# Will this change to a Trainium2 kernel pass its check?

The kernel runs 3 model parts in a row (bertb, ebf, cerebras) on the 8 cores of one Trainium2 chip. It is written with Tile and Bass and kept as a source tree under src/, which a build step joins into one file. The check builds it, runs it in the instruction-level simulator with the race detector on, and compares the outputs with a reference. The source before the change passes.

## The change

~~~diff
--- a/src/bertb/load.py
+++ b/src/bertb/load.py
@@ -10,8 +10,13 @@
 def projections(p):
     for name in ("k", "q", "v"):
         w, src = p.new("bertb.w" + name), p.ins["bertb_w_" + name][:, :].rearrange("(c k) n -> k c n", k=PARTS)
-        p.sp.dma_start(out=w[:, :, 0:64], in_=src[:, :, bass.ds(p.pid * 64, 64)])
-        p.sp.dma_start(out=w[:, :, 64:128], in_=src[:, :, bass.ds(p.pair * 64 + 512, 64)])
+        p.queue.dma_start(out=w[:, :, 0:64], in_=src[:, :, bass.ds(p.pid * 64, 64)])
+        p.queue.dma_start(out=w[:, :, 64:128], in_=src[:, :, bass.ds(p.pair * 64 + 512, 64)])
+def output_projection(p):
+    wo, src = p.new("bertb.wo"), p.ins["bertb_w_o"]
+    p.sp.dma_start(out=wo[0:64, :, :], in_=src[0:512, :].rearrange("(r d) n -> d r n", d=64))
+    for odd in range(2):
+        p.sp.dma_start(out=wo[64:128, odd::2, :], in_=src[512:768, :].rearrange("(r d) n -> d r n", d=64))
 def residuals(p):
     for part, lo in ((MAIN, SPLIT), (HEAD, 0)):
         p.sp.dma_start(out=p.new("bertb.x_" + part.name)[:], in_=p.ins["bertb_x"][bass.ds(p.pid * part.rows + lo, part.rows), :])
--- a/src/bertb/mix.py
+++ b/src/bertb/mix.py
@@ -5,12 +5,12 @@
     return exchange.Round(p, [p.new("bertb.mixT_" + part.name)[:] for part in (MAIN, HEAD)]).open()
 def send(p, r, part):
     r.all_to_all(p.get("bertb.stage_" + part.name)[:], "R p (S t) -> S p R t", t=part.rows)
-def project(p, bank, stream, part, wide):
+def project(p, bank, part, wide):
     name, n, mixT = part.name, part.rows, p.get("bertb.mixT_" + part.name)
     ps = wide.next([1024], parts=n)
     terms = [(p.get("ident")[:n, :n], p.get("bertb.x_" + name)[:]), bank.term(p, "b_o", n)]
-    wo = [stream.take(f"bertb.wo{i}") for i in range(2)]
-    rows(p, ps, terms + [(mixT[:, r, :], wo[r // 4][:, r % 4, :]) for r in range(8)], D)
+    wo = p.get("bertb.wo")
+    rows(p, ps, terms + [(mixT[:, r, :], wo[:, r, :]) for r in range(8)], D)
     return ps
 def normal(p, part, ps):
     norm.normal_rows(p, p.new("bertb.z_" + part.name), ps, part.rows)
--- a/src/bertb/plan.py
+++ b/src/bertb/plan.py
@@ -25,17 +25,9 @@
     for name in ("b_o", "b_down", "g_m", "b_m"):
         bank.add(name, "bertb_" + name, 0, D)
     return bank
-def wo_source(half):
-    def source(p):
-        src, r0 = p.ins["bertb_w_o"], 4 * half
-        out = [((slice(0, 64), slice(None), slice(None)), src[r0 * 64 : (r0 + 4) * 64, :].rearrange("(r d) n -> d r n", d=64))]
-        shared = src[512 + r0 * 32 : 512 + r0 * 32 + 128, :].rearrange("(r d) n -> d r n", d=64)
-        return out + [((slice(64, 128), slice(odd, 4, 2), slice(None)), shared) for odd in range(2)]
-    return source
 def loads():
-    out = [Load(f"bertb.wo{i}", [4, D], wo_source(i)) for i in range(2)]
-    out += [Load("bertb.up", [KC * FF], packed_source("bertb_w_up", 4), slots=4)]
-    return out + [Load(f"bertb.down{i}", [KC, D], rows_source("bertb_w_down", i * KC, KC)) for i in range(4)]
+    up = Load("bertb.up", [KC * FF], packed_source("bertb_w_up", 4), slots=4)
+    return [up] + [Load(f"bertb.down{i}", [KC, D], rows_source("bertb_w_down", i * KC, KC)) for i in range(4)]
 def bufs():
     b = []
     def add(key, free, first, last, dtype=BF16, **kw):
@@ -46,6 +38,7 @@
         add(name, [KC, 128], "b.load", "b.qkv")
     for name in ("qT", "kA", "kB"):
         add(name, [TOKENS], "b.load", "b.attn")
+    add("wo", [8, D], "b.load", "b.mix")
     add("qB", [TOKENS // 2], "b.qkv", "b.attn")
     add("v", [QT, 128], "b.qkv", "b.attn")
     add("p", [TOKENS], "b.attn", "b.attn", slots=3)
--- a/src/cerebras/attention.py
+++ b/src/cerebras/attention.py
@@ -5,17 +5,24 @@
 def emit(p, cols, ring):
     qT, kT, v, stage = (p.get("cerebras.qT"), p.get("cerebras.kT"), p.get("cerebras.v"), p.new("cerebras.stage"))
     causal, shared = p.get("cerebras.causal"), p.get("cerebras.causal_b")
-    units = [(qT[:, 0, t * PARTS : (t + 1) * PARTS], 0, causal[:, t, :], [(4 * t, None)]) for t in range(QT)]
-    units.append((p.get("cerebras.qB")[:], 1, shared[:], [(0, constants.EVEN), (4, constants.ODD)]))
-    for q, head, mask, places in units:
-        s, probs, pT, scratch, mix = (ring.next([TOKENS]), p.new("cerebras.p"), p.new("cerebras.pT"), p.new("cerebras.s"), p.new("cerebras.mix"))
-        p.pe.matmul(s[:], lhsT=q, rhs=kT[:, head, :], start=True, stop=True)
-        total = exp_rows_biased(p, probs[:], s[:], mask, scratch[:], PARTS, scratch[:])
-        transpose_probs(p, ring, probs, pT[:], PARTS, PARTS, range(QT), "dve")
-        o = ring.next([PARTS])
+    units = [(p.get("cerebras.qB")[:], 1, shared[:], [(0, constants.EVEN), (4, constants.ODD)])]
+    units += [(qT[:, 0, t * PARTS : (t + 1) * PARTS], 0, causal[:, t, :], [(4 * t, None)]) for t in range(QT)]
+    probs, totals, scores = ([], [], [])
+    for q, head, mask, _ in units:
+        scores.append(ring.next([TOKENS]))
+        p.pe.matmul(scores[-1][:], lhsT=q, rhs=kT[:, head, :], start=True, stop=True)
+    for (q, head, mask, _), s in zip(units, scores):
+        probs.append(p.new("cerebras.p"))
+        totals.append(exp_rows_biased(p, probs[-1][:], s[:], mask, PARTS))
+    outs = []
+    for (q, head, mask, _), x in zip(units, probs):
+        pT, o = p.new("cerebras.pT"), ring.next([PARTS])
+        transpose_probs(p, ring, x, pT[:], PARTS, PARTS, range(QT), "dve")
         weighted_rows(p, o[:], lambda i: pT[:, i, :], lambda i: v[:, i, head * 128 : (head + 1) * 128], QT)
+        outs.append(o)
+    for (q, head, mask, places), o, total in zip(units, outs, totals):
+        mix, oT = p.new("cerebras.mix"), ring.next([PARTS], BF16)
         p.dve.tensor_scalar(out=mix[:], in0=o[:], scalar1=inverse(p, total, PARTS), scalar2=None, op0=ALU.mult)
-        oT = ring.next([PARTS], BF16)
         p.pe.transpose(oT[:], mix[:], p.get("ident")[:])
         for at, keep in places:
             put(p, stage[:, at : at + 4, head, :], oT[:].rearrange("p (s t) -> p s t", t=OWN), cols.col(p, f"v{head}"), keep)
--- a/src/cerebras/plan.py
+++ b/src/cerebras/plan.py
@@ -65,7 +65,6 @@
         add(name, [2, TOKENS], "qkv", "attn")
     add("qB", [PARTS], "qkv", "attn")
     add("v", [QT, 256], "qkv", "attn")
-    add("s", [TOKENS], "attn", "attn", F32, slots=3)
     add("p", [TOKENS], "attn", "attn", slots=3)
     add("pT", [QT, PARTS], "attn", "attn", slots=3)
     add("mix", [PARTS], "attn", "attn", slots=3)
--- a/src/common/constants.py
+++ b/src/common/constants.py
@@ -28,7 +28,7 @@
     p.pool.memset(p.new("neg_half")[:], -0.5)
 def load_masks(p):
     table = p.nc.inline_tensor(mask_table(), name="core_masks")
-    p.sp.dma_start(out=p.new("masks")[:], in_=table[bass.ds(p.pid, 1), :, :].rearrange("a p c -> (a p) c"))
+    p.queue.dma_start(out=p.new("masks")[:], in_=table[bass.ds(p.pid, 1), :, :].rearrange("a p c -> (a p) c"))
 def mask(p, column, lo=0, hi=PARTS, n=1):
     return p.get("masks")[lo:hi, column : column + n]
 
--- a/src/common/program.py
+++ b/src/common/program.py
@@ -6,9 +6,9 @@
         self.flip = 0
     def stage(self, name):
         self.arena.now = name
-    def read_index(self):
-        self.pid = self.sp.partition_id()
-        self.pair = self.nc.s_assert_within(self.pid >> 1, 0, 3)
+    def read_index(self, engine):
+        pid = engine.partition_id()
+        self.pid, self.pair, self.queue = pid, self.nc.s_assert_within(pid >> 1, 0, 3), engine
     def evac_engine(self):
         self.flip ^= 1
         return "dve" if self.flip else "act"
--- a/src/common/softmax.py
+++ b/src/common/softmax.py
@@ -1,9 +1,9 @@
 from src.common.types import ALU, AF, BF16, F32, PARTS
-def exp_rows_biased(p, probs, scores, bias, scratch, rows, flat):
+def exp_rows_biased(p, probs, scores, bias, rows):
     top = p.small.tile([PARTS, 1], F32, name="top")
-    p.dve.tensor_tensor_reduce(out=scratch, in0=scores, in1=bias, op0=ALU.add, op1=ALU.min, scale=-1.0, scalar=1e30, accum_out=top[:rows, :])
+    p.dve.tensor_tensor_reduce(out=scores, in0=scores, in1=bias, op0=ALU.add, op1=ALU.min, scale=-1.0, scalar=1e30, accum_out=top[:rows, :])
     total = p.small.tile([PARTS, 1], F32, name="total")
-    p.act.activation(probs, flat, AF.Exp, bias=top[:rows, :], scale=-1.0, accum_out=total[:rows, :])
+    p.act.activation(probs, scores, AF.Exp, bias=top[:rows, :], scale=-1.0, accum_out=total[:rows, :])
     return total[:rows, :]
 def inverse(p, total, rows):
     inv = p.small.tile([PARTS, 1], F32, name="inv")
--- /dev/null
+++ b/src/common/warm.py
@@ -0,0 +1,5 @@
+def warm(p, n, bank):
+    ps, moving = p.arena.banks(bank, [512], name="warm"), p.get("ident")[:].unsqueeze(1).to_broadcast([128, 4, 128])
+    for _ in range(n):
+        p.pe.matmul(ps[:].rearrange("p (a b) -> p a b", a=4), lhsT=p.get("ident")[:], rhs=moving, start=True, stop=True)
+
--- a/src/ebf/attention.py
+++ b/src/ebf/attention.py
@@ -22,10 +22,10 @@
     c, pos = h // 2, stream.take(f"ebf.pos{h // 6}")
     q, k_all = p.get("ebf.qO" if h % 2 else "ebf.qE"), p.get("ebf.k_all")[:].rearrange("p r (c t) -> p r c t", t=OWN)
     halves = lambda x: x.rearrange("p (i t) -> p i t", i=2)
-    s, probs, scratch = ring.next([2, 512], parts=COLS), p.new("ebf.p"), p.new("ebf.s")
+    s, probs = ring.next([2, 512], parts=COLS), p.new("ebf.p")
     for i in range(2):
         p.pe.matmul(s[:, i, :HALF], lhsT=q[:, c, :], rhs=k_all[:, 4 * i : 4 * i + 4, c, :], start=True, stop=True)
-    total = exp_rows_biased(p, probs[:], s[:, :, :HALF], halves(pos[:, h % 6, :]), halves(scratch[:]), COLS, scratch[:])
+    total = exp_rows_biased(p, halves(probs[:]), s[:, :, :HALF], halves(pos[:, h % 6, :]), COLS)
     if h % 6 == 5:
         stream.done(f"ebf.pos{h // 6}")
     return probs, total
--- a/src/ebf/plan.py
+++ b/src/ebf/plan.py
@@ -22,8 +22,8 @@
 def loads():
     out = [Load("ebf." + key, [KC * D], packed_source("ebf_w_" + key[1])) for key in ("wk", "wv", "wq")]
     out += [Load(f"ebf.in{2 - i}", [KC, FF], packed_cols_source("ebf_w_in", (1 - i) * FF, FF), slots=2) for i in range(2)]
-    out += [Load(f"ebf.out{i}", [KC, D], rows_source("ebf_w_out", i * KC, KC)) for i in range(2)]
-    out += [Load(f"ebf.pos{i}", [HEADS // 2, TOKENS], position_source(i), parts=COLS) for i in range(2)]
+    pos = [Load(f"ebf.pos{i}", [HEADS // 2, TOKENS], position_source(i), parts=COLS) for i in range(2)]
+    out += pos[:1] + [Load(f"ebf.out{i}", [KC, D], rows_source("ebf_w_out", i * KC, KC)) for i in range(2)] + pos[1:]
     half = lambda i: Load(f"ebf.merge{i}", [KC, D], rows_source("ebf_w_merge", i * KC, KC))
     out += [half(1), Load("ebf.wo", [KC * D], packed_source("ebf_w_o")), half(0)]
     out += [Load("ebf.mup", [KC * FF], packed_source("ebf_w_mup", 2), slots=2)]
@@ -41,7 +41,7 @@
         return out + [(rows(HALO + OWN, COLS), view(0, HALO)[:, :, bass.ds(before, TOKENS)])]
     return source
 def taps():
-    cols = Columns("taps", "b.load", "b.qkv", "e.attn")
+    cols = Columns("taps", "b.load", "b.mix", "b.ffn")
     cols.add("taps", TAPS * FC, matrix("ebf_taps"))
     cols.add("merge_taps", MERGE_TAPS * FC, matrix("ebf_merge_taps"))
     return cols
@@ -49,19 +49,19 @@
     b = []
     def add(key, free, first, last, dtype=BF16, **kw):
         b.append(Buf("ebf." + key, free, dtype, first, last, **kw))
-    add("diag", [TAPS * FC, 128], "b.attn", "e.attn")
-    add("merge_diag", [MERGE_TAPS * FC, 128], "b.attn", "e.merge")
+    add("diag", [TAPS * FC, 128], "b.ffn", "e.attn")
+    add("merge_diag", [MERGE_TAPS * FC, 128], "b.ffn", "e.merge")
     add("z", [D], "e.front", "e.front", parts=OWN)
     add("ends", [2, KC, HALO], "e.front", "e.front")
-    add("edges", [8, 2 * KC * HALO], "b.ffn", "e.kv")
+    add("edges", [8, 2 * KC * HALO], "e.front", "e.kv")
     add("pick", [2, KC * HALO, 8], "e.kv", "e.kv", F32)
     add("halo", [2, KC * HALO], "e.kv", "e.kv", F32)
     add("hA", [KC, COLS], "e.front", "e.kv")
     add("hG", [KC, COLS], "e.front", "e.gate")
     add("k_own", [KC, OWN], "e.kv", "e.kv")
     add("v_own", [D], "e.kv", "e.kv", parts=OWN)
-    add("k_all", [8, KC * OWN], "b.ffn", "e.attn")
-    add("v_all", [8, D], "b.ffn", "e.attn", parts=OWN)
+    add("k_all", [8, KC * OWN], "e.front", "e.attn")
+    add("v_all", [8, D], "e.front", "e.attn", parts=OWN)
     add("qE", [KC, COLS], "b.attn", "e.attn")
     add("qO", [KC, COLS], "b.attn", "e.attn")
     add("gate", [FC, COLS], "e.gate", "e.attn")
@@ -70,7 +70,6 @@
     add("gated", [FC, NEAR], "e.attn", "e.attn")
     add("pair", [FC, NEAR], "e.attn", "e.merge")
     add("merged", [FC, OWN], "e.attn", "e.merge")
-    add("s", [TOKENS], "e.attn", "e.attn", F32, parts=COLS, slots=2)
     add("p", [TOKENS], "e.attn", "e.attn", parts=COLS, slots=2)
     add("pT", [8, COLS], "e.attn", "e.attn", parts=OWN, slots=2)
     add("mix", [D], "e.attn", "e.merge", parts=COLS)
--- a/src/schedule.py
+++ b/src/schedule.py
@@ -23,6 +23,8 @@
 from src.common.program import Program
 from src.common.stream import Stream
 from src.common.types import BF16
+from src.common.warm import warm
+from src.common.weave import Filler
 from src.common.weave import run as run_all
 from src.common.weave import weave
 from src.ebf import attention as ebf_attention
@@ -68,27 +70,28 @@
             cerebras(p, stream, cols[2], banks[2], narrow, spreads[1])
 def load(p, stream, cols, banks, taps):
     bertb_load.inputs(p)
-    p.read_index()
+    p.read_index(p.act)
     bertb_load.projections(p)
+    cols[0].load(p, p.act)
+    constants.load_masks(p)
     constants.emit(p)
     bertb_qkv.clear(p)
+    warm(p, 8, 5)
+    bertb_load.output_projection(p)
+    stream.start()
+    p.read_index(p.sp)
     taps.load(p, p.pool)
-    cols[0].load(p, p.sp)
-    constants.load_masks(p)
-    stream.start()
-    bertb_load.residuals(p)
     for b in banks:
         b.emit(p, p.pool)
     cols[1].load(p, p.pool)
     cols[2].load(p, p.sp)
+    bertb_load.residuals(p)
 def bertb(p, stream, cols, bank, taps, narrow, wide):
     p.stage("b.qkv")
     bertb_qkv.emit(p, cols[0], narrow)
-    taps.turn(p, 7)
     p.stage("b.attn")
     r, lanes = bertb_mix.open_round(p), Lanes(p, "bertb")
     ebf_front.clear_queries(p)
-    ebf_front.diagonals(p, taps, "ebf.diag", "taps", TAPS * FC, FC)
     for part in PARTS_HERE:
         p.new("bertb.mix_" + part.name)
         p.new("bertb.stage_" + part.name)
@@ -96,34 +99,36 @@
     bertb_mix.send(p, r, MAIN)
     bertb_mix.send(p, r, HEAD)
     r.close()
-    ebf_front.diagonals(p, taps, "ebf.merge_diag", "merge_taps", MERGE_TAPS * FC, FC)
     p.stage("b.mix")
     bertb_qkv.spread_norm_rows(p, bank, narrow)
-    cols[1].turn(p, 3)
-    cols[2].turn(p, 3)
-    bertb_mix.normal(p, MAIN, bertb_mix.project(p, bank, stream, MAIN, wide))
-    rows = bertb_mix.project(p, bank, stream, HEAD, wide)
-    stream.done("bertb.wo0", "bertb.wo1")
+    for c in (taps, cols[1], cols[2]):
+        c.turn(p, 3)
+    bertb_mix.normal(p, MAIN, bertb_mix.project(p, bank, MAIN, wide))
+    rows = bertb_mix.project(p, bank, HEAD, wide)
     bertb_mix.turn(p, cols[0], MAIN, narrow)
     bertb_mix.normal(p, HEAD, rows)
     p.stage("b.ffn")
+    ebf_front.diagonals(p, taps, "ebf.diag", "taps", TAPS * FC, FC)
     run_all(bertb_ffn.up(p, cols[0], stream, MAIN, narrow))
     bertb_mix.turn(p, cols[0], HEAD, narrow)
+    run_all(bertb_ffn.up(p, cols[0], stream, HEAD, narrow))
+    stream.done("bertb.up")
+    stream.hold()
     run_all(bertb_ffn.down_main(p, bank, stream, wide))
+    ebf_front.diagonals(p, taps, "ebf.merge_diag", "merge_taps", MERGE_TAPS * FC, FC)
 def ebf(p, stream, all_cols, banks, narrow, wide, spread):
     cols, bank = all_cols[1], banks[1]
+    p.stage("e.front")
     y0 = [bertb_out.tensor(p, part) for part in PARTS_HERE]
     r = ebf_kv.open_round(p, bertb_out.places(*y0))
     spread.emit(p, p.nc.inline_tensor(cerebras_tables.average(64), name="average64"))
-    p.stage("e.front")
     ebf_front.normal(p)
-    run_all(bertb_ffn.up(p, all_cols[0], stream, HEAD, narrow))
-    stream.done("bertb.up")
-    stream.hold()
+    head = Filler(bertb_ffn.down_head(p, banks[0], stream, narrow, spread))
+    head.some(22)
     ebf_front.own(p, r, cols, narrow)
     p.stage("e.kv")
     arrived = ebf_kv.emit(p, r, cols, bank, stream, wide, narrow)
-    run_all(bertb_ffn.down_head(p, banks[0], stream, narrow, spread))
+    head.rest()
     stream.done(*(f"bertb.down{i}" for i in range(4)))
     ebf_front.halo(p, cols)
     ebf_gate.queries(p, cols, stream, narrow)
@@ -140,7 +145,6 @@
     cerebras_tables.consts(p)
     ebf_merge.finish(p, cols, stream, BankRing(p.arena, [2, 3, 4, 5], "m"))
     bertb_out.store(p, *y0)
-    stream.hold()
     p.stage("e.mlp")
     ebf_mlp.emit(p, cols, bank, stream, wide, narrow)
 def cerebras(p, stream, cols, bank, narrow, spread):
@@ -148,17 +152,20 @@
     y1_rows = ebf_out.rows(p)
     r = cerebras_front.open_round(p, y1_rows)
     spread.emit(p, p.nc.inline_tensor(cerebras_tables.average(32), name="average32"))
-    stream.resume(cerebras_front.emit(p, r, narrow))
+    cerebras_front.emit(p, r, narrow)
+    warm(p, 20, 7)
     cerebras_front.spread(p, cols)
     p.stage("c.qkv")
+    cerebras_qkv.emit(p, cols, stream, narrow)
     ebf_out.send(p, r)
-    cerebras_qkv.emit(p, cols, stream, narrow)
     cerebras_front.residual(p, y1_rows)
     p.stage("c.attn")
     cerebras_attention.emit(p, cols, narrow)
     cerebras_mix.send(p, r)
+    warm(p, 16, 7)
     p.stage("c.mix")
     cerebras_mix.emit(p, r, cols, bank, stream, narrow, spread)
+    warm(p, 16, 7)
     p.stage("c.ffn")
     ebf_out.store(p, y1_rows)
     cerebras_ffn.emit(p, r, cols, stream, BankRing(p.arena, [0, 1], "f"))
~~~

## Review

The diff moves ebf.k_all, ebf.v_all and ebf.edges from first stage b.ffn to e.front, moves the HEAD up and down work, removes a stream hold and adds warm matmuls on banks 5 and 7. What order of stages, rounds and bank rings does src/schedule.py set before the change?

~~~text
$ cat -n src/schedule.py | sed -n '36,115p'
36	from src.ebf.config import FC, MERGE_TAPS, TAPS
37	STAGES = ["b.load", "b.qkv", "b.attn", "b.mix", "b.ffn", "e.front", "e.kv", "e.gate", "e.attn", "e.merge", "e.mlp"]
38	STAGES += ["c.front", "c.qkv", "c.attn", "c.mix", "c.ffn", "c.out"]
39	ENGINES = {getattr(mybir.EngineType, name) for name in ("PE", "Activation", "DVE", "Pool", "SP")}
40	def hand_over():
41	    return [
42	        Buf("y0.main", [768], BF16, "b.ffn", "e.merge", parts=96),
43	        Buf("y0.head", [384], BF16, "e.kv", "e.merge"),
44	        Buf("y1.own", [768], BF16, "e.mlp", "c.qkv", parts=96),
45	    ]
46	def all_loads():
47	    return bertb_plan.loads() + ebf_plan.loads() + cerebras_plan.loads()
48	def run(tc, ins, outs):
49	    cols = [bertb_plan.columns(), ebf_plan.columns(), cerebras_plan.columns()]
50	    banks = [bertb_plan.row_bank(), ebf_plan.row_bank(), cerebras_plan.row_bank()]
51	    bufs = constants.bufs(STAGES[0], STAGES[-1]) + Stream.bufs(STAGES[0], STAGES[-1]) + hand_over()
52	    bufs += bertb_plan.bufs() + ebf_plan.bufs() + cerebras_plan.bufs()
53	    taps = ebf_plan.taps()
54	    spreads = Blocked("average64", 64, 768, "b.ffn", "e.kv"), Blocked("average32", 32, 1536, "c.front", "c.ffn")
55	    for x in (*cols, *banks, taps, *spreads):
56	        bufs += x.bufs()
57	    arena = Arena(tc, STAGES, bufs)
58	    with tc.sbuf_pool(name="small", bufs=6) as small, tc.sbuf_pool(name="arena", bufs=1) as sbuf, tc.psum_pool(name="banks", bufs=1) as psum:
59	        arena.open(sbuf, psum)
60	        p = Program(tc, ins, outs, arena)
61	        p.small = small
62	        stream = Stream(p, all_loads())
63	        narrow, wide = BankRing(arena, [0, 1, 2, 3], "n"), BankRing(arena, [4, 6], "w")
64	        with tc.manual_schedule(engines=ENGINES):
65	            load(p, stream, cols, banks, taps)
66	            bertb(p, stream, cols, banks[0], taps, narrow, wide)
67	            ebf(p, stream, cols, banks, narrow, wide, spreads[0])
68	            cerebras(p, stream, cols[2], banks[2], narrow, spreads[1])
69	def load(p, stream, cols, banks, taps):
70	    bertb_load.inputs(p)
71	    p.read_index()
72	    bertb_load.projections(p)
73	    constants.emit(p)
74	    bertb_qkv.clear(p)
75	    taps.load(p, p.pool)
76	    cols[0].load(p, p.sp)
77	    constants.load_masks(p)
78	    stream.start()
79	    bertb_load.residuals(p)
80	    for b in banks:
81	        b.emit(p, p.pool)
82	    cols[1].load(p, p.pool)
83	    cols[2].load(p, p.sp)
84	def bertb(p, stream, cols, bank, taps, narrow, wide):
85	    p.stage("b.qkv")
86	    bertb_qkv.emit(p, cols[0], narrow)
87	    taps.turn(p, 7)
88	    p.stage("b.attn")
89	    r, lanes = bertb_mix.open_round(p), Lanes(p, "bertb")
90	    ebf_front.clear_queries(p)
91	    ebf_front.diagonals(p, taps, "ebf.diag", "taps", TAPS * FC, FC)
92	    for part in PARTS_HERE:
93	        p.new("bertb.mix_" + part.name)
94	        p.new("bertb.stage_" + part.name)
95	    bertb_attention.emit(p, cols[0], lanes, bertb_attention.units(MAIN) + bertb_attention.units(HEAD))
96	    bertb_mix.send(p, r, MAIN)
97	    bertb_mix.send(p, r, HEAD)
98	    r.close()
99	    ebf_front.diagonals(p, taps, "ebf.merge_diag", "merge_taps", MERGE_TAPS * FC, FC)
100	    p.stage("b.mix")
101	    bertb_qkv.spread_norm_rows(p, bank, narrow)
102	    cols[1].turn(p, 3)
103	    cols[2].turn(p, 3)
104	    bertb_mix.normal(p, MAIN, bertb_mix.project(p, bank, stream, MAIN, wide))
105	    rows = bertb_mix.project(p, bank, stream, HEAD, wide)
106	    stream.done("bertb.wo0", "bertb.wo1")
107	    bertb_mix.turn(p, cols[0], MAIN, narrow)
108	    bertb_mix.normal(p, HEAD, rows)
109	    p.stage("b.ffn")
110	    run_all(bertb_ffn.up(p, cols[0], stream, MAIN, narrow))
111	    bertb_mix.turn(p, cols[0], HEAD, narrow)
112	    run_all(bertb_ffn.down_main(p, bank, stream, wide))
113	def ebf(p, stream, all_cols, banks, narrow, wide, spread):
114	    cols, bank = all_cols[1], banks[1]
115	    y0 = [bertb_out.tensor(p, part) for part in PARTS_HERE]
~~~

Lines 37-115 of src/schedule.py showed that ebf starts in stage b.ffn, because p.stage("e.front") comes after line 115, and that one Arena serves buffers by stage. The change moves that stage call up. How does src/common/arena.py, named by Arena and p.arena.banks, place buffers and banks?

~~~text
$ cat -n src/common/arena.py | sed -n '1,80p'
1	import random
2	from src.common.types import BANK, F32, PARTS, width
3	SBUF_BYTES = 192 * 1024 - 512
4	class Buf:
5	    def __init__(self, key, free, dtype, first, last, parts=PARTS, slots=1, at=None):
6	        self.key, self.free, self.dtype, self.parts, self.slots, self.at = key, list(free), dtype, parts, slots, at
7	        self.first, self.last = first, last
8	        size = width(dtype)
9	        for n in free:
10	            size *= n
11	        self.slot_bytes = -(-size // 32) * 32
12	        self.bytes = self.slot_bytes * slots
13	class Arena:
14	    def __init__(self, tc, stages, bufs):
15	        self.tc, self.order = tc, {name: i for i, name in enumerate(stages)}
16	        self.bufs, self.turn, self.live, self.now = {}, {}, {}, stages[0]
17	        for b in bufs:
18	            assert b.key not in self.bufs, b.key
19	            self.bufs[b.key] = b
20	        self._place()
21	    def _life(self, b):
22	        return self.order[b.first], self.order[b.last]
23	    def _place(self):
24	        todo = [b for b in self.bufs.values() if b.at is None]
25	        rng, span = random.Random(1), lambda b: self._life(b)[1] - self._life(b)[0] + 1
26	        for attempt in range(400):
27	            wobble = {b.key: rng.uniform(1 - attempt / 400, 1 + attempt / 400) for b in todo}
28	            steps = 2 + attempt % 6
29	            order = sorted(todo, key=lambda b: (-span(b) // steps, -b.bytes * wobble[b.key]))
30	            spot = self._first_fit(order)
31	            if spot:
32	                for b in todo:
33	                    b.at = spot[b.key]
34	                return
35	        load = {s: sum(b.bytes for b in self.bufs.values() if self._life(b)[0] <= i <= self._life(b)[1]) for s, i in self.order.items()}
36	        raise AssertionError(f"no room in {SBUF_BYTES} bytes; bytes in use by stage: {load}")
37	    def _first_fit(self, order):
38	        placed = [(*self._life(b), b.at, b.at + b.bytes) for b in self.bufs.values() if b.at is not None]
39	        spot = {}
40	        for b in order:
41	            s, e = self._life(b)
42	            assert s <= e, b.key
43	            at = 0
44	            for lo, hi in sorted((lo, hi) for first, last, lo, hi in placed if first <= e and s <= last):
45	                if at + b.bytes <= lo:
46	                    break
47	                at = max(at, hi)
48	            if at + b.bytes > SBUF_BYTES:
49	                return None
50	            spot[b.key] = at
51	            placed.append((s, e, at, at + b.bytes))
52	        return spot
53	    def table(self):
54	        rows = sorted((b for b in self.bufs.values() if b.at is not None), key=lambda b: (self._life(b)[0], b.at))
55	        return "\n".join(f"{b.key:24s} {b.at:7d} +{b.bytes:6d} {b.first}..{b.last}" for b in rows)
56	    def open(self, sbuf, psum):
57	        self.sbuf, self.psum = sbuf, psum
58	    def new(self, key):
59	        b = self.bufs[key]
60	        first, last = self._life(b)
61	        assert first <= self.order[self.now] <= last, f"{key} is planned for {b.first}..{b.last}, not for {self.now}"
62	        turn = self.turn[key] = (self.turn.get(key, -1) + 1) % b.slots
63	        name = key.replace(".", "_")
64	        t = self.sbuf.tile([b.parts, *b.free], b.dtype, name=f"{name}_{turn}", offset=b.at + turn * b.slot_bytes)
65	        self.live[key] = t
66	        return t
67	    def get(self, key):
68	        assert self.order[self.now] <= self._life(self.bufs[key])[1], f"{key} is used in {self.now}, after its last stage"
69	        return self.live[key]
70	    def banks(self, bank, free, dtype=F32, parts=PARTS, name="ps"):
71	        size = width(dtype)
72	        for n in free:
73	            size *= n
74	        assert bank * BANK + size <= 8 * BANK, (name, bank, free)
75	        return self.psum.tile([parts, *free], dtype, name=f"{name}_b{bank}", offset=bank * BANK)
76	class BankRing:
77	    def __init__(self, arena, banks, name):
78	        self.arena, self.list, self.name, self.n = arena, list(banks), name, 0
79	    def next(self, free, dtype=F32, parts=PARTS):
80	        bank = self.list[self.n % len(self.list)]
~~~

Lines 21-66 of src/common/arena.py place buffers by first and last stage, so new stages may move addresses, and line 61 asserts a stage window. The change calls up for HEAD in b.ffn and runs down_head partly in e.front, while y0.head starts in e.kv. What does src/bertb/ffn.py allocate and use there, and where does it yield?

~~~text
$ cat -n src/bertb/ffn.py | sed -n '1,60p'
1	from src.bertb.config import D, FC, HEAD, KC, MAIN
2	from src.common import norm
3	from src.common.linear import evac, features, rows_pieces
4	from src.common.types import AF
5	def up(p, cols, stream, part, ring):
6	    name, n = part.name, part.rows
7	    hT, hid = p.get("bertb.hT_" + name), p.new("bertb.hid_" + name)
8	    w = stream.take("bertb.up")[:].rearrange("q (c n) -> q c n", c=KC)
9	    for m in range(FC):
10	        ps = ring.next([n])
11	        features(p, ps[:], lambda k: w[:, k, m * 128 : (m + 1) * 128], lambda k: hT[:, k, :], KC)
12	        evac(p, hid[:, m, :], ps[:], bias=cols.col(p, "b_up", m), func=AF.Gelu_apprx_tanh)
13	        yield
14	def down_main(p, bank, stream, wide):
15	    n, hT, hid = MAIN.rows, p.get("bertb.hT_main"), p.get("bertb.hid_main")
16	    ps, w = wide.next([1024], parts=n), [stream.take(f"bertb.down{i}") for i in range(4)]
17	    terms = [bank.term(p, "b_down", n)] + [(hid[:, k, :], w[k // KC][:, k % KC, :]) for k in range(FC)]
18	    yield from rows_pieces(p, ps, terms, D, residual(p, hT))
19	    mean, rstd = norm.row_stats(p, [ps[:, 0:384], ps[:, 384:768]], n)
20	    gain, bias = p.get("bertb.gain"), p.get("bertb.bias")
21	    norm.normalize_affine(p, p.new("y0.main")[:], ps[:, :D], mean, rstd, gain[:n, :], bias[:n, :], p.new("bertb.t_main")[:])
22	def residual(p, hT):
23	    for c in range(KC):
24	        first = -(-(512 - c) // KC)
25	        for lo, hi in ((0, first), (first, 128)):
26	            yield hT[:, c, :], p.get("ident")[:, lo:hi], slice(KC * lo + c, KC * (hi - 1) + c + 1, KC)
27	def down_head(p, bank, stream, ring, spread):
28	    n, hT, hid = HEAD.rows, p.get("bertb.hT_head"), p.get("bertb.hid_head")
29	    ps, w = ring.next([512]), [stream.take(f"bertb.down{i}") for i in range(4)]
30	    ones, row = bank.term(p, "b_down", n)
31	    terms = [(ones, lambda cols: row[:, cols])]
32	    terms += [(hid[:, k, :], lambda cols, k=k: w[k // KC][:, k % KC, cols]) for k in range(FC)]
33	    out = ps[:, : spread.span]
34	    pieces = spread.rows(p, out, terms)
35	    next(pieces)
36	    for c in range(KC):
37	        per = spread.span // KC
38	        for j in range(spread.blocks):
39	            tile = out[j * n : (j + 1) * n, c :: KC]
40	            p.pe.matmul(tile, lhsT=hT[:, c, :], rhs=p.get("ident")[:, j * per : (j + 1) * per], start=False, stop=False, skip_group_check=True, tile_position=(0, j * n))
41	    yield from pieces
42	    mean, rstd = norm.spread_stats(p, ring, out, p.get(spread.key)[:])
43	    gain, bias, t = p.get("bertb.gain_head"), p.get("bertb.bias_head"), p.new("bertb.t_head")
44	    norm.normalize_affine(p, p.new("y0.head")[:], out, mean, rstd, gain[:], bias[:], t[:])
~~~

Lines 29, 35-41 of src/bertb/ffn.py take one narrow bank for down_head and keep accumulating into it across yields; new order calls own and kv emit with the same ring before head.rest(). What does BankRing.next do after line 80, and does it skip a bank still in use?

~~~text
$ cat -n src/common/arena.py | sed -n '76,90p'
76	class BankRing:
77	    def __init__(self, arena, banks, name):
78	        self.arena, self.list, self.name, self.n = arena, list(banks), name, 0
79	    def next(self, free, dtype=F32, parts=PARTS):
80	        bank = self.list[self.n % len(self.list)]
81	        self.n += 1
82	        return self.arena.banks(bank, free, dtype, parts, f"{self.name}{len(free)}")
~~~

Whether another tile lands on that bank between head.some(22) and head.rest() then depends on how many times other code calls ring.next. Which lines in src/ call next on a ring, define the class Filler or its methods, hold or resume the stream, or define spread rows?

~~~text
$ grep -rnE '(ring|narrow|wide)\.next\(|class Filler|def (some|rest|hold|resume|rows|rows_pieces|start|take|done|weave|run)\b|yield' src
src/ebf/kv.py:12:        ps = ring.next([OWN])
src/ebf/kv.py:16:    ps = wide.next([1024], parts=OWN)
src/ebf/mlp.py:12:        ps = ring.next([OWN])
src/ebf/mlp.py:17:    ps = wide.next([1024], parts=OWN)
src/ebf/merge.py:5:def start(p, bank, stream, banks):
src/ebf/merge.py:10:    yield from rows_pieces(p, ps, terms, D, stop=False)
src/ebf/merge.py:17:        out = ring.next([NEAR])
src/ebf/gate.py:8:        ps = ring.next([COLS])
src/ebf/gate.py:18:        ps = wide.next([1024], parts=COLS)
src/ebf/gate.py:26:        ps = ring.next([COLS])
src/ebf/gate.py:31:    yield from padded(p, cols, ring, p.get("ebf.both"))
src/ebf/gate.py:32:    yield from convolve(p, ring)
src/ebf/gate.py:33:    yield from project(p, cols, stream, ring)
src/ebf/gate.py:35:    yield from merge_convolve(p, ring, range(KC, FC))
src/ebf/gate.py:41:        yield
src/ebf/gate.py:48:        ps = ring.next([4, NEAR])
src/ebf/gate.py:51:            yield
src/ebf/gate.py:57:        ps = ring.next([NEAR])
src/ebf/gate.py:60:        yield
src/ebf/gate.py:71:        ps = ring.next([3, OWN])
src/ebf/gate.py:76:            yield
src/ebf/attention.py:12:            yield
src/ebf/attention.py:17:            yield
src/ebf/attention.py:20:            yield
src/ebf/attention.py:25:    s, probs, scratch = ring.next([2, 512], parts=COLS), p.new("ebf.p"), p.new("ebf.s")
src/ebf/attention.py:33:    o, v_all = ring.next([HD], parts=COLS), p.get("ebf.v_all")
src/ebf/out.py:3:def rows(p):
src/schedule.py:48:def run(tc, ins, outs):
src/common/norm.py:15:    ps = ring.next([2])
src/common/stream.py:27:    def start(self):
src/common/stream.py:48:    def take(self, key):
src/common/stream.py:51:    def done(self, *keys):
src/common/stream.py:57:    def hold(self):
src/common/stream.py:59:    def resume(self, after=None):
src/common/weave.py:1:def run(pieces):
src/common/weave.py:4:class Filler:
src/common/weave.py:7:    def some(self, n):
src/common/weave.py:11:    def rest(self):
src/common/weave.py:13:def weave(one, other, ratio):
src/common/blocked.py:13:    def rows(self, p, out, terms):
(67 lines in all)
~~~

Lines 79-82 of src/common/arena.py skip no bank: next takes the list in turn. Class Filler exists at src/common/weave.py:4, and src/ebf/kv.py:12 calls next. How many narrow banks does kv.emit take between head.some(22) and head.rest(), and does its round take k_all, v_all and edges, which the diff moves to e.front?

~~~text
$ cat -n src/ebf/kv.py | sed -n '1,40p'
1	from src.common import exchange
2	from src.common.linear import evac, features, rows
3	from src.ebf.config import D, HALO, KC, OWN
4	def open_round(p, y0_places):
5	    return exchange.Round(p, [p.new("ebf." + key)[:] for key in ("edges", "k_all", "v_all")] + y0_places).open()
6	def emit(p, r, cols, bank, stream, wide, ring):
7	    hA = p.get("ebf.hA")
8	    wk, wv = (stream.take("ebf." + key)[:].rearrange("q (c n) -> q c n", c=KC) for key in ("wk", "wv"))
9	    k_own, v_own = p.new("ebf.k_own"), p.new("ebf.v_own")
10	    own = lambda k: hA[:, k, HALO : HALO + OWN]
11	    for m in range(KC):
12	        ps = ring.next([OWN])
13	        features(p, ps[:], lambda k: wk[:, k, m * 128 : (m + 1) * 128], own, KC)
14	        evac(p, k_own[:, m, :], ps[:], bias=cols.col(p, "b_k", m))
15	    r.gather(k_own[:].rearrange("p c t -> p (c t)"))
16	    ps = wide.next([1024], parts=OWN)
17	    rows(p, ps, [bank.term(p, "b_v", OWN)] + [(own(k), wv[:, k, :]) for k in range(KC)], D)
18	    stream.done("ebf.wk", "ebf.wv")
19	    evac(p, v_own[:], ps[:, :D])
20	    return r.gather(v_own[:])
~~~

Line 12 of src/ebf/kv.py takes one narrow bank per m of KC inside emit, before head.rest(); line 5 shows the round's targets (edges, k_all, v_all and the y0 places), lines 15 and 20 two gathers, not how they signal. How many narrow banks do own and normal of src/ebf/front.py take?

~~~text
$ cat -n src/ebf/front.py | sed -n '1,60p'
1	from src.common import constants, norm
2	from src.common.linear import transpose_halves
3	from src.common.types import ALU, AX, CORES, PARTS
4	from src.ebf.config import HALO, KC, OWN
5	def normal(p):
6	    norm.normal_rows(p, p.new("ebf.z"), p.get("y0.main"), OWN)
7	def own(p, r, cols, ring):
8	    hA, hG, ends = p.new("ebf.hA"), p.new("ebf.hG"), p.new("ebf.ends")
9	    zT = transpose_halves(p, ring, p.get("ebf.z"), OWN, KC, KC)
10	    for lo, engine in ((0, p.dve.tensor_copy), (KC // 2, p.act.copy)):
11	        chunks = slice(lo, lo + KC // 2)
12	        for side, at in ((0, 0), (1, OWN - HALO)):
13	            engine(ends[:, side, chunks, :], zT[lo][3][:, :, at : at + HALO])
14	    r.gather(ends[:].rearrange("p s c t -> p (s c t)"))
15	    spread(p, cols, zT, lambda h, c: h[:, c, HALO : HALO + OWN], hA, hG)
16	def halo(p, cols):
17	    edges, halo = p.get("ebf.edges")[:].rearrange("p r (s f) -> p s f r", s=2), p.new("ebf.halo")
18	    pick = p.new("ebf.pick")
19	    for side, column in ((0, constants.BEFORE), (1, constants.AFTER)):
20	        one = constants.mask(p, column, n=CORES).unsqueeze(1).to_broadcast([PARTS, KC * HALO, CORES])
21	        p.dve.tensor_tensor(out=pick[:, side], in0=edges[:, 1 - side], in1=one, op=ALU.mult)
22	        p.dve.tensor_reduce(out=halo[:, side, :], in_=pick[:, side], axis=AX.X, op=ALU.add)
23	    place = lambda h, c: h[:].rearrange("p c (g f) -> p c g f", f=HALO)[:, c, 0::25, :]
24	    zT = [("dve" if c < 3 else "act", c, halo[:].rearrange("p s (c f) -> p c s f", f=HALO)[:, c], None) for c in range(KC)]
25	    spread(p, cols, zT, place, p.get("ebf.hA"), p.get("ebf.hG"))
26	def spread(p, cols, zT, place, hA, hG):
27	    for h, name in ((hA, "a"), (hG, "g")):
28	        for engine, c, x, _ in zT:
29	            norm.affine(p, place(h, c), x, cols.col(p, "g_" + name, c), cols.col(p, "b_" + name, c), engine)
30	def diagonals(p, cols, key, name, n, step):
31	    out = p.new(key)
32	    for lo in range(0, n, step):
33	        ident = p.get("ident")[:].unsqueeze(1).to_broadcast([PARTS, step, PARTS])
34	        taps = cols.cols(p, name, n)[:, lo : lo + step].unsqueeze(2).to_broadcast([PARTS, step, PARTS])
35	        p.pool.tensor_tensor(out=out[:, lo : lo + step, :], in0=ident, in1=taps, op=ALU.mult)
36	def clear_queries(p):
37	    p.pool.memset(p.new("ebf.qE")[64:], 0.0)
38	    p.pool.memset(p.new("ebf.qO")[:64], 0.0)
~~~

Lines 9-14 of src/ebf/front.py hand the ring to transpose_halves and read zT after; line 12 of kv.py then takes KC more. Whether some(22) can finish down_head, whose y0.head starts in e.kv, and what pieces spread rows yields are still open. What is the body of Filler, and which lines define Blocked.rows and spread_stats?

~~~text
$ grep -rnE '^ *(FC|KC|D|FF|D, .*|.*KC.*) = [0-9].*|^(KC|FC|D|FF|HEAD|MAIN|SPLIT|.*, KC.*|.*, FC.*) = |self\.(pieces|it|n|gen|one|blocks|span|steps|work)\b|next\(|yield|islice|for .* in (self|pieces|range\(n\))|def (transpose_halves|spread_stats|rows|rows_pieces|some|rest)' src/common
src/common/norm.py:10:def spread_stats(p, ring, x, average):
src/common/norm.py:15:    ps = ring.next([2])
src/common/arena.py:24:        todo = [b for b in self.bufs.values() if b.at is None]
src/common/arena.py:35:        load = {s: sum(b.bytes for b in self.bufs.values() if self._life(b)[0] <= i <= self._life(b)[1]) for s, i in self.order.items()}
src/common/arena.py:38:        placed = [(*self._life(b), b.at, b.at + b.bytes) for b in self.bufs.values() if b.at is not None]
src/common/arena.py:54:        rows = sorted((b for b in self.bufs.values() if b.at is not None), key=lambda b: (self._life(b)[0], b.at))
src/common/arena.py:78:        self.arena, self.list, self.name, self.n = arena, list(banks), name, 0
src/common/arena.py:79:    def next(self, free, dtype=F32, parts=PARTS):
src/common/arena.py:80:        bank = self.list[self.n % len(self.list)]
src/common/arena.py:81:        self.n += 1
src/common/stream.py:17:        for load in self.loads:
src/common/stream.py:45:            for part, src in pieces:
src/common/stream.py:63:def rows_source(name, lo, n):
src/common/rowbank.py:16:        for name, source, lo, n in self.loads:
src/common/lanes.py:17:            for e, n in self.count.items():
src/common/lanes.py:35:        return [(e, n) for e, n in self.count.items() if n]
src/common/weave.py:2:    for _ in pieces:
src/common/weave.py:6:        self.pieces = iter(pieces)
src/common/weave.py:7:    def some(self, n):
src/common/weave.py:8:        for _ in range(n):
src/common/weave.py:9:            if next(self.pieces, self) is self:
src/common/weave.py:11:    def rest(self):
src/common/weave.py:12:        run(self.pieces)
src/common/columns.py:5:        self.key, self.first, self.ready, self.last, self.at, self.loads, self.n = key, first, ready, last, {}, [], 0
src/common/columns.py:8:        if self.n % PARTS + chunks > PARTS:
src/common/columns.py:9:            self.n += PARTS - self.n % PARTS
src/common/columns.py:10:        self.at[name] = self.n
src/common/columns.py:11:        self.loads.append((self.n, chunks, source))
src/common/columns.py:12:        self.n += chunks
src/common/columns.py:18:        return -(-self.n // PARTS)
src/common/columns.py:21:            Buf(self.key + ".rows", [self.blocks(), PARTS], BF16, self.first, self.ready),
src/common/columns.py:22:            Buf(self.key + ".cols", [self.blocks() * PARTS], F32, self.first, self.last),
src/common/columns.py:30:        for at, chunks, source in self.loads:
src/common/columns.py:36:        for at, chunks, name in self.packs:
src/common/columns.py:41:        for b in range(self.blocks()):
src/common/columns.py:42:            n = max(at % PARTS + chunks for at, chunks, _ in self.loads if at // PARTS == b)
src/common/blocked.py:5:        self.key, self.own, self.blocks, self.span = key, own, PARTS // own, width * own // PARTS
src/common/blocked.py:12:        return slice(j * self.span, (j + 1) * self.span)
src/common/blocked.py:13:    def rows(self, p, out, terms):
src/common/blocked.py:15:            for j in range(self.blocks):
(51 lines in all)
~~~

Lines 7-9 of src/common/weave.py advance the generator at most n times, and lines 11-12 run the remainder; the bodies of Blocked.rows, spread_stats and transpose_halves did not show. How do src/common/blocked.py lines after 13 yield, and what are KC and FC?

~~~text
$ grep -rnE '(KC|FC|FF|D|OWN|HEAD|SPLIT)\b.* = [^=]*[0-9]|for i, \(|yield$|yield from|for .* in enumerate|def transpose_halves|tiles? = .*ring\.next|ring\.next|x = \[ring' src
src/ebf/config.py:1:TOKENS, D, HEADS, HD, FF = 768, 768, 12, 64, 1536
src/ebf/config.py:2:KC, FC = D // 128, FF // 128
src/ebf/config.py:3:OWN, HALO = 96, 4
src/ebf/kv.py:12:        ps = ring.next([OWN])
src/ebf/mlp.py:12:        ps = ring.next([OWN])
src/ebf/merge.py:10:    yield from rows_pieces(p, ps, terms, D, stop=False)
src/ebf/merge.py:17:        out = ring.next([NEAR])
src/ebf/gate.py:8:        ps = ring.next([COLS])
src/ebf/gate.py:26:        ps = ring.next([COLS])
src/ebf/gate.py:31:    yield from padded(p, cols, ring, p.get("ebf.both"))
src/ebf/gate.py:32:    yield from convolve(p, ring)
src/ebf/gate.py:33:    yield from project(p, cols, stream, ring)
src/ebf/gate.py:35:    yield from merge_convolve(p, ring, range(KC, FC))
src/ebf/gate.py:41:        yield
src/ebf/gate.py:48:        ps = ring.next([4, NEAR])
src/ebf/gate.py:51:            yield
src/ebf/gate.py:57:        ps = ring.next([NEAR])
src/ebf/gate.py:60:        yield
src/ebf/gate.py:71:        ps = ring.next([3, OWN])
src/ebf/gate.py:76:            yield
src/ebf/attention.py:12:            yield
src/ebf/attention.py:17:            yield
src/ebf/attention.py:20:            yield
src/ebf/attention.py:25:    s, probs, scratch = ring.next([2, 512], parts=COLS), p.new("ebf.p"), p.new("ebf.s")
src/ebf/attention.py:33:    o, v_all = ring.next([HD], parts=COLS), p.get("ebf.v_all")
src/common/norm.py:5:    for i, x in enumerate(pieces):
src/common/norm.py:15:    ps = ring.next([2])
src/common/arena.py:15:        self.tc, self.order = tc, {name: i for i, name in enumerate(stages)}
src/common/constants.py:6:EVEN, ODD, LEFT, RIGHT, EVEN_LOW, ODD_LOW, BEFORE, AFTER, WIDTH = 0, 1, 2, 3, 4, 5, 8, 16, 24
src/common/constants.py:17:        t[r, :, EVEN], t[r, :, ODD] = r % 2 == 0, r % 2 == 1
src/common/blocked.py:14:        for i, (stationary, moving) in enumerate(terms):
src/common/blocked.py:19:            yield
src/common/linear.py:12:    for i, (stationary, moving) in enumerate(terms):
src/common/linear.py:17:        yield
src/common/linear.py:30:    ps = ring.next([chunks, rows], BF16, parts)
src/common/linear.py:35:def transpose_halves(p, ring, src, rows, chunks, packed=0):
src/common/softmax.py:13:    ps = ring.next([len(tiles), rows], BF16, parts)
src/common/softmax.py:14:    for i, t in enumerate(tiles):
src/cerebras/mix.py:10:    ps, half = ring.next([SPAN]), 768
src/cerebras/config.py:1:TOKENS, D, HEADS, HD, FF = 256, 1536, 12, 128, 6144
(68 lines in all)
~~~

Lines 14 and 19 of src/common/blocked.py yield once per term, and src/ebf/config.py:2 gives KC = 768 // 128 = 6, so kv.emit takes six narrow banks; transpose_halves at linear.py:35 is unread. What does the Tile library do when a tile at a fixed offset overlaps one whose later users still follow: wait, refuse or overwrite?

~~~text
$ grep -rnE '(released|overlap|deadlock|Deadlock|cycle|alias).*(tile|release|offset|slot|wait|order)' docs
(library or docs, not printed)
~~~

The docs search pointed to line 48 of docs/trainium-docs/programming-models/02-tile.md, on tiles placed by offset that may overlap, and cut that line off. What does it say of a write to a newer overlapping tile, and of a later access to the older tile, as down_head's bank needs?

~~~text
$ cat -n docs/trainium-docs/programming-models/02-tile.md | sed -n '44,54p'
(library or docs, not printed)
~~~

By line 48 of 02-tile.md, where tiles placed by offset share bytes, Tile holds back the first write of a tile until the last use of every tile written there before it. What FC in src/bertb/config.py decides whether some(22) leaves down_head pieces behind, or ends it in e.front where y0.head may not be allocated?

~~~text
$ grep -rnE . src/bertb/config.py
1:TOKENS, D, HEADS, HD, FF = 1280, 768, 12, 64, 3072
2:KC, FC = D // 128, FF // 128
3:SPLIT = 512
4:QT = TOKENS // 128
5:SCALE = 0.125
6:class Part:
7:    def __init__(self, name, tile, tiles, rows, at):
8:        self.name, self.tile, self.tiles, self.rows, self.at = name, tile, tiles, rows, at
9:        self.half = tiles // 2
10:        self.lo, self.hi = tile * 128, (tile + tiles) * 128
11:MAIN = Part("main", 4, 6, 96, 0)
12:HEAD = Part("head", 0, 4, 64, 3)
13:PARTS_HERE = (MAIN, HEAD)
~~~

src/bertb/config.py lines 1-2 give FC = 3072 // 128 = 24, so down_head has 1 + 24 = 25 terms; one is taken at ffn.py:35 and 22 by some(22), leaving two. y0.head is not reached in e.front. Placement, queues, warm banks and the round stay open. Does the changed kernel fail, as the bank order says, by waits that never end?

## Verdict

1. The change splits down_head: head.some(22), then own and kv.emit, then head.rest(). Before, run_all ran it whole after kv.emit.
2. ffn.py:29 takes one bank of narrow, [0, 1, 2, 3] (schedule.py:63). arena.py:79-82 takes banks in turn and skips none in use.
3. FC is 24 (bertb/config.py:1-2), so there are 25 terms (ffn.py:31-32), one yield each (blocked.py:14, 19). One goes at ffn.py:35 and 22 in some(22); two terms and the statistics (ffn.py:42-44) stay for head.rest(). The y0.head window (arena.py:61, schedule.py:43) therefore does not fire in e.front.
4. Between them kv.py:11-12 takes KC = 6 banks (ebf/config.py:1-2); 6 exceeds the 4 of the ring. transpose_halves (front.py:9) receives the ring too; its count was not read. Some kv tile therefore lies on the bank of down_head.
5. By the Tile page, the first write to that tile waits for the last use of the earlier tile. That use, in head.rest(), is emitted later; ffn.py:40 names p.pe, and the features matmuls likely run there too. In manual order each waits for the other. This weighs most: deadlock.
6. Open, unread: the removed hold and resume, p.queue on act, warm banks 5 and 7, exp_rows_biased in place, and remote writes to k_all, v_all and edges in e.front. Each weighs less than step 5.

Forecast: deadlock.

## The check

~~~text
tile_stack_bertb_ebf_cerebras.py: 44 modules, 1640 lines
E   concourse.bass_interp.DeadlockException: Deadlock detected!
E   Tile n1_b3_1836 (needed by I-1837, InstMatmult from src/common/linear.py:7) is waiting for a slot of tag 'offset=6144 bytes=2048 bufs=1 align_bytes=32' of pool 'banks' (bufs=1); all of that tag's slots are held by n1_b3_1738.
E   If the tiles on a line above must be live at the same time, raise bufs= for their tag or give some of them another tag.
E   If tiles on the same bytes must be live at the same time, give one of them other bytes, for example with offset= or a larger ring window.
Core 0 deadlocked waiting for tile slot n1_b3_1836 (space=PSUM, bytes=262144, tag=Some("offset=6144 bytes=2048 bufs=1 align_bytes=32_banks_101")) in I-1837
(cores stuck: [0]; every core's waits and its program are in check.log)
1 failed
~~~

## Finding the cause

The build stopped on tile n1_b3_1836 at bank 3, held by n1_b3_1738, so the answer on the bank is yes. The writer is at src/common/linear.py:7. Which banks does transpose_halves take in src/common/linear.py, and is either of its tiles still live when the features matmuls need a slot?

~~~text
$ cat -n src/common/linear.py | sed -n '1,56p'
1	from src.common.types import AF, ALU, BF16, PARTS
2	from src.common.weave import run
3	def cuts(n, step=512):
4	    return [(lo, min(lo + step, n)) for lo in range(0, n, step)]
5	def features(p, out, weight, moving, chunks):
6	    for k in range(chunks):
7	        p.pe.matmul(out, lhsT=weight(k), rhs=moving(k), start=k == 0, stop=k == chunks - 1)
8	def rows(p, out, terms, width, blocks=()):
9	    run(rows_pieces(p, out, terms, width, blocks))
10	def rows_pieces(p, out, terms, width, blocks=(), start=True, stop=True):
11	    spans = cuts(width)
12	    for i, (stationary, moving) in enumerate(terms):
13	        for lo, hi in spans:
14	            p.pe.matmul(out[:, lo:hi], lhsT=stationary, rhs=moving[:, lo:hi], start=start and i == 0, stop=stop and i == len(terms) - 1)
15	        for left, right, columns in blocks if i == 0 else ():
16	            p.pe.matmul(out[:, columns], lhsT=left, rhs=right, start=False, stop=False, skip_group_check=True)
17	        yield
18	def evac(p, out, x, bias=None, scale=None, engine=None, func=None):
19	    if func is not None:
20	        return p.act.activation(out, x, func, bias=bias if bias is not None else 0.0, scale=1.0)
21	    engine = engine or p.evac_engine()
22	    if scale is not None:
23	        return p.dve.tensor_scalar(out=out, in0=x, scalar1=bias, scalar2=scale, op0=ALU.add, op1=ALU.mult)
24	    if engine == "dve":
25	        if bias is None:
26	            return p.dve.tensor_copy(out, x)
27	        return p.dve.tensor_scalar(out=out, in0=x, scalar1=bias, scalar2=None, op0=ALU.add)
28	    return p.act.copy(out, x) if bias is None else p.act.activation(out, x, AF.Identity, bias=bias, scale=1.0)
29	def transpose_chunks(p, ring, src, rows, chunks, parts=PARTS, lo=0, packed=0):
30	    ps = ring.next([chunks, rows], BF16, parts)
31	    for c in range(chunks):
32	        cols = slice(lo + c, packed * parts, packed) if packed else slice((lo + c) * parts, (lo + c + 1) * parts)
33	        p.pe.transpose(ps[:, c, :], src[:rows, cols], p.get("ident")[:rows, :rows])
34	    return ps
35	def transpose_halves(p, ring, src, rows, chunks, packed=0):
36	    half = chunks // 2
37	    out = []
38	    for lo, engine in ((0, "dve"), (half, "act")):
39	        ps = transpose_chunks(p, ring, src, rows, half, lo=lo, packed=packed)
40	        out += [(engine, lo + c, ps[:, c, :], ps) for c in range(half)]
41	    return out
~~~

Lines 35-41 of src/common/linear.py take two banks, read in front.py's spread before kv.emit begins, so the second kv tile lands on the fourth bank after down_head's. Which narrow calls and stream calls stand around head.some(22) and head.rest() in the changed src/schedule.py, where a separate ring must fit?

~~~text
$ cat -n src/schedule.py | sed -n '108,174p'
108	    bertb_mix.turn(p, cols[0], MAIN, narrow)
109	    bertb_mix.normal(p, HEAD, rows)
110	    p.stage("b.ffn")
111	    ebf_front.diagonals(p, taps, "ebf.diag", "taps", TAPS * FC, FC)
112	    run_all(bertb_ffn.up(p, cols[0], stream, MAIN, narrow))
113	    bertb_mix.turn(p, cols[0], HEAD, narrow)
114	    run_all(bertb_ffn.up(p, cols[0], stream, HEAD, narrow))
115	    stream.done("bertb.up")
116	    stream.hold()
117	    run_all(bertb_ffn.down_main(p, bank, stream, wide))
118	    ebf_front.diagonals(p, taps, "ebf.merge_diag", "merge_taps", MERGE_TAPS * FC, FC)
119	def ebf(p, stream, all_cols, banks, narrow, wide, spread):
120	    cols, bank = all_cols[1], banks[1]
121	    p.stage("e.front")
122	    y0 = [bertb_out.tensor(p, part) for part in PARTS_HERE]
123	    r = ebf_kv.open_round(p, bertb_out.places(*y0))
124	    spread.emit(p, p.nc.inline_tensor(cerebras_tables.average(64), name="average64"))
125	    ebf_front.normal(p)
126	    head = Filler(bertb_ffn.down_head(p, banks[0], stream, narrow, spread))
127	    head.some(22)
128	    ebf_front.own(p, r, cols, narrow)
129	    p.stage("e.kv")
130	    arrived = ebf_kv.emit(p, r, cols, bank, stream, wide, narrow)
131	    head.rest()
132	    stream.done(*(f"bertb.down{i}" for i in range(4)))
133	    ebf_front.halo(p, cols)
134	    ebf_gate.queries(p, cols, stream, narrow)
135	    p.stage("e.gate")
136	    ebf_gate.first(p, cols, bank, stream, wide, narrow)
137	    stream.resume(arrived)
138	    p.stage("e.attn")
139	    pair = BankRing(p.arena, [0, 1], "g")
140	    total = lambda: p.arena.banks(0, [1024], parts=96, name="x3")
141	    weave(ebf_attention.emit(p, stream), chain(ebf_gate.second(p, cols, stream, pair), ebf_merge.start(p, bank, stream, total)), 1.0)
142	    bertb_out.send(p, r)
143	    r.close()
144	    p.stage("e.merge")
145	    cerebras_tables.consts(p)
146	    ebf_merge.finish(p, cols, stream, BankRing(p.arena, [2, 3, 4, 5], "m"))
147	    bertb_out.store(p, *y0)
148	    p.stage("e.mlp")
149	    ebf_mlp.emit(p, cols, bank, stream, wide, narrow)
150	def cerebras(p, stream, cols, bank, narrow, spread):
151	    p.stage("c.front")
152	    y1_rows = ebf_out.rows(p)
153	    r = cerebras_front.open_round(p, y1_rows)
154	    spread.emit(p, p.nc.inline_tensor(cerebras_tables.average(32), name="average32"))
155	    cerebras_front.emit(p, r, narrow)
156	    warm(p, 20, 7)
157	    cerebras_front.spread(p, cols)
158	    p.stage("c.qkv")
159	    cerebras_qkv.emit(p, cols, stream, narrow)
160	    ebf_out.send(p, r)
161	    cerebras_front.residual(p, y1_rows)
162	    p.stage("c.attn")
163	    cerebras_attention.emit(p, cols, narrow)
164	    cerebras_mix.send(p, r)
165	    warm(p, 16, 7)
166	    p.stage("c.mix")
167	    cerebras_mix.emit(p, r, cols, bank, stream, narrow, spread)
168	    warm(p, 16, 7)
169	    p.stage("c.ffn")
170	    ebf_out.store(p, y1_rows)
171	    cerebras_ffn.emit(p, r, cols, stream, BankRing(p.arena, [0, 1], "f"))
172	    cerebras_ffn.total(p, bank, narrow, spread)
173	    p.stage("c.out")
174	    cerebras_out.emit(p, r)
~~~

What stream.hold and stream.resume do, which the changed schedule uses, is still unread. What do hold, resume, take and done of src/common/stream.py order, and could a removed hold block a load?

~~~text
$ cat -n src/common/stream.py | sed -n '1,64p'
1	from src.common import order
2	from src.common.arena import Buf
3	from src.common.types import BF16, PARTS
4	SLOT = 9216
5	SLOTS = 11
6	UNDER_WAY = 3
7	class Load:
8	    def __init__(self, key, shape, source, parts=PARTS, slots=1):
9	        self.key, self.shape, self.source, self.parts, self.slots = key, list(shape), source, parts, slots
10	class Stream:
11	    def __init__(self, p, loads):
12	        self.p, self.loads, self.tiles, self.next, self.held = p, loads, {}, 0, False
13	        self.sems = [p.tc.alloc_semaphore(f"stream{i}") for i in range(UNDER_WAY)]
14	        self.at, self.oldest, self.over = self._positions(), 0, set()
15	    def _positions(self):
16	        out, n = {}, 0
17	        for load in self.loads:
18	            if n % SLOTS + load.slots > SLOTS:
19	                n += SLOTS - n % SLOTS
20	            out[load.key] = n
21	            n += load.slots
22	        assert len(out) == len(self.loads)
23	        return out
24	    @staticmethod
25	    def bufs(first, last):
26	        return [Buf("ring", [SLOT // 2], BF16, first, last, slots=SLOTS, at=0)]
27	    def start(self):
28	        self._fill()
29	    def _fill(self, after=None):
30	        while self.next < len(self.loads):
31	            load = self.loads[self.next]
32	            used = self.at[self.loads[self.oldest].key] if self.oldest < self.next else self.at[load.key]
33	            if self.at[load.key] + load.slots - used > SLOTS:
34	                return
35	            section = self._issue(load)
36	            if after is not None:
37	                order.behind(self.p, section, after.ins)
38	    def _issue(self, load):
39	        p, sem = self.p, self.sems[self.next % len(self.sems)]
40	        self.next += 1
41	        at = p.arena.bufs["ring"].at + self.at[load.key] % SLOTS * SLOT
42	        tile = self.tiles[load.key] = p.arena.sbuf.tile([load.parts, *load.shape], BF16, name=load.key.replace(".", "_"), offset=at)
43	        pieces = load.source(p)
44	        with p.tc.tile_critical(name="load_" + load.key, done={(sem, 16 * len(pieces)): [tile[:]]}) as section:
45	            for part, src in pieces:
46	                p.sp.dma_start(out=tile[part], in_=src).then_inc(sem, 16)
47	        return section
48	    def take(self, key):
49	        assert key in self.tiles, f"{key} is not under way yet"
50	        return self.tiles[key]
51	    def done(self, *keys):
52	        self.over |= set(keys)
53	        while self.oldest < self.next and self.loads[self.oldest].key in self.over:
54	            self.oldest += 1
55	        if not self.held:
56	            self._fill()
57	    def hold(self):
58	        self.held = True
59	    def resume(self, after=None):
60	        self.held = False
61	        self._fill(after)
62	ALL = (slice(None),) * 3
63	def rows_source(name, lo, n):
64	    return lambda p: [(ALL, p.ins[name][lo * PARTS : (lo + n) * PARTS, :].rearrange("(c k) n -> k c n", k=PARTS))]
~~~

Lines 116 and 137 of src/schedule.py and lines 51-61 of src/common/stream.py showed hold delaying loads until resume, and no blocked load there. The diff also keeps several narrow banks live in cerebras attention, where the same ring law holds. On which engines do put and the rest of src/cerebras/attention.py run?

~~~text
$ cat -n src/cerebras/attention.py | sed -n '1,45p'
1	from src.cerebras.config import OWN, QT, TOKENS
2	from src.common import constants
3	from src.common.softmax import exp_rows_biased, inverse, transpose_probs, weighted_rows
4	from src.common.types import ALU, BF16, PARTS
5	def emit(p, cols, ring):
6	    qT, kT, v, stage = (p.get("cerebras.qT"), p.get("cerebras.kT"), p.get("cerebras.v"), p.new("cerebras.stage"))
7	    causal, shared = p.get("cerebras.causal"), p.get("cerebras.causal_b")
8	    units = [(p.get("cerebras.qB")[:], 1, shared[:], [(0, constants.EVEN), (4, constants.ODD)])]
9	    units += [(qT[:, 0, t * PARTS : (t + 1) * PARTS], 0, causal[:, t, :], [(4 * t, None)]) for t in range(QT)]
10	    probs, totals, scores = ([], [], [])
11	    for q, head, mask, _ in units:
12	        scores.append(ring.next([TOKENS]))
13	        p.pe.matmul(scores[-1][:], lhsT=q, rhs=kT[:, head, :], start=True, stop=True)
14	    for (q, head, mask, _), s in zip(units, scores):
15	        probs.append(p.new("cerebras.p"))
16	        totals.append(exp_rows_biased(p, probs[-1][:], s[:], mask, PARTS))
17	    outs = []
18	    for (q, head, mask, _), x in zip(units, probs):
19	        pT, o = p.new("cerebras.pT"), ring.next([PARTS])
20	        transpose_probs(p, ring, x, pT[:], PARTS, PARTS, range(QT), "dve")
21	        weighted_rows(p, o[:], lambda i: pT[:, i, :], lambda i: v[:, i, head * 128 : (head + 1) * 128], QT)
22	        outs.append(o)
23	    for (q, head, mask, places), o, total in zip(units, outs, totals):
24	        mix, oT = p.new("cerebras.mix"), ring.next([PARTS], BF16)
25	        p.dve.tensor_scalar(out=mix[:], in0=o[:], scalar1=inverse(p, total, PARTS), scalar2=None, op0=ALU.mult)
26	        p.pe.transpose(oT[:], mix[:], p.get("ident")[:])
27	        for at, keep in places:
28	            put(p, stage[:, at : at + 4, head, :], oT[:].rearrange("p (s t) -> p s t", t=OWN), cols.col(p, f"v{head}"), keep)
29	def put(p, out, x, bias, keep):
30	    if keep is None:
31	        p.dve.tensor_scalar(out=out, in0=x, scalar1=bias, scalar2=None, op0=ALU.add)
32	    else:
33	        p.dve.tensor_scalar(out=out, in0=x, scalar1=bias, scalar2=constants.mask(p, keep), op0=ALU.add, op1=ALU.mult)
~~~

The banks taken per unit in cerebras attention depend on transpose_probs, whose ring.next stood at src/common/softmax.py:13. How many banks does one call of transpose_probs take, and which engine copies them out?

~~~text
$ cat -n src/common/softmax.py | sed -n '1,40p'
1	from src.common.types import ALU, AF, BF16, F32, PARTS
2	def exp_rows_biased(p, probs, scores, bias, rows):
3	    top = p.small.tile([PARTS, 1], F32, name="top")
4	    p.dve.tensor_tensor_reduce(out=scores, in0=scores, in1=bias, op0=ALU.add, op1=ALU.min, scale=-1.0, scalar=1e30, accum_out=top[:rows, :])
5	    total = p.small.tile([PARTS, 1], F32, name="total")
6	    p.act.activation(probs, scores, AF.Exp, bias=top[:rows, :], scale=-1.0, accum_out=total[:rows, :])
7	    return total[:rows, :]
8	def inverse(p, total, rows):
9	    inv = p.small.tile([PARTS, 1], F32, name="inv")
10	    p.dve.reciprocal(inv[:rows, :], total)
11	    return inv[:rows, :]
12	def transpose_probs(p, ring, probs, out, rows, parts, tiles, engine):
13	    ps = ring.next([len(tiles), rows], BF16, parts)
14	    for i, t in enumerate(tiles):
15	        p.pe.transpose(ps[:, i, :], probs[:rows, t * parts : (t + 1) * parts], p.get("ident")[:rows, :rows])
16	    if engine == "dve":
17	        p.dve.tensor_copy(out, ps[:])
18	    else:
19	        p.act.copy(out, ps[:])
20	def weighted_rows(p, out, probs_t, values, tiles):
21	    for i in range(tiles):
22	        p.pe.matmul(out, lhsT=probs_t(i), rhs=values(i), start=i == 0, stop=i == tiles - 1)
~~~

Line 13 of src/common/softmax.py takes one bank per call with a dve copy, and put in src/cerebras/attention.py:31-33 runs on dve. With 12 takes, oT of the first unit would share a bank with o of the second, whose mix comes after put on dve. How strictly does manual_schedule keep the emitted order per engine?

~~~text
$ grep -rnE manual_schedule lib/concourse/tile.py
(nothing)
~~~

The pattern manual_schedule has no line in lib/concourse/tile.py, so strictness stays unanswered. Where do the docs say whether the engines listed keep the emitted order, which decides if oT of the first unit waits on o of the second for ever in cerebras attention?

~~~text
$ grep -rnE 'manual_schedule\(|in program order.*(engine|schedul)' docs/trainium-docs/programming-models/02-tile.md
(library or docs, not printed)
~~~

Line 184 of 02-tile.md says that, inside a manual_schedule region, each engine given in engines= issues in the order written, and src/schedule.py:64 passes the five of line 39, so the order is strict there. The count of cerebras attention takes rests on QT, which no line has shown for cerebras. What is QT in src/cerebras/config.py?

~~~text
$ grep -rnE . src/cerebras/config.py
1:TOKENS, D, HEADS, HD, FF = 256, 1536, 12, 128, 6144
2:KC = D // 128
3:OWN, BLOCKS, SPAN = 32, 4, 384
4:FF_OWN = FF // 8
5:FC = FF_OWN // 128
6:QT = TOKENS // 128
7:SCALE = 0.088388348
8:MASKED = -1e30
~~~

src/cerebras/config.py:6 gives QT = 256 // 128 = 2, so cerebras attention takes 3 score banks, 3 times 2 and 3 for oT, 12 in all. With four banks, oT of the first unit (tenth) falls on o of the second (sixth). Do separate rings at src/schedule.py lines 126-130 and 163 let the build order every instruction?

n1_b3_1836 waits for bank 3, held by n1_b3_1738. down_head takes that bank at ffn.py:29; head.some(22) runs 23 of its 25 terms. own then takes two banks (linear.py:35-41) and kv.emit a third; the second of its six lands on bank 3, since BankRing.next skips none. The holder's last use stands in head.rest(), after kv.emit, and PE keeps the written order: a cycle. Splitting down_head set it off. Attention of cerebras has a second cycle, on the lines read: of 12 takes the tenth, oT of the first unit, shares a bank with the sixth, o of the second. Its last use is mix on dve, written after put of the first oT on dve, which waits for that oT.

~~~diff
--- a/src/schedule.py
+++ b/src/schedule.py
@@ -123,11 +123,12 @@
     r = ebf_kv.open_round(p, bertb_out.places(*y0))
     spread.emit(p, p.nc.inline_tensor(cerebras_tables.average(64), name="average64"))
     ebf_front.normal(p)
-    head = Filler(bertb_ffn.down_head(p, banks[0], stream, narrow, spread))
+    head = Filler(bertb_ffn.down_head(p, banks[0], stream, BankRing(p.arena, [3, 0], "h"), spread))
+    beside = BankRing(p.arena, [0, 1, 2], "k")
     head.some(22)
-    ebf_front.own(p, r, cols, narrow)
+    ebf_front.own(p, r, cols, beside)
     p.stage("e.kv")
-    arrived = ebf_kv.emit(p, r, cols, bank, stream, wide, narrow)
+    arrived = ebf_kv.emit(p, r, cols, bank, stream, wide, beside)
     head.rest()
     stream.done(*(f"bertb.down{i}" for i in range(4)))
     ebf_front.halo(p, cols)
@@ -160,7 +161,7 @@
     ebf_out.send(p, r)
     cerebras_front.residual(p, y1_rows)
     p.stage("c.attn")
-    cerebras_attention.emit(p, cols, narrow)
+    cerebras_attention.emit(p, cols, BankRing(p.arena, [0, 1, 2, 3, 4, 5], "a"))
     cerebras_mix.send(p, r)
     warm(p, 16, 7)
     p.stage("c.mix")
~~~

The build likely orders every instruction: bank 3 stays with down_head until head.rest(), and with six banks the first oT shares a bank with the o already read. The check likely passes; the moved remote buffers and the stream loads, whose ordering was not read to the end, are the remaining risk.

~~~text
tile_stack_bertb_ebf_cerebras.py: 44 modules, 1641 lines
Relative error of output 0 in the simulator: 3.565e-03
Relative error of output 1 in the simulator: 5.371e-03
Relative error of output 2 in the simulator: 5.911e-03
1 passed
~~~

The fix was run again with one part left out at a time (lines of the changed kernel):
- src/schedule.py:126: needed; without it: E   NameError: name 'beside' is not defined
- src/schedule.py:128: needed; without it: E   concourse.bass_interp.DeadlockException: Deadlock detected!
- src/schedule.py:130: needed; without it: E   concourse.bass_interp.DeadlockException: Deadlock detected!
- src/schedule.py:163: needed; without it: E   concourse.bass_interp.DeadlockException: Deadlock detected!

## Why

src/bertb/ffn.py:29 takes one narrow bank for down_head, and the change leaves its last two terms and the statistics to head.rest(), written after own and kv.emit. BankRing.next hands out four banks in turn: after two for own and one for kv.emit's first tile, the second kv tile falls on that bank. Its first matmul waits for the older tile's last use, which needs PE matmuls written later. The build stopped with n1_b3_1836 waiting for n1_b3_1738; undoing line 128 or 130 of src/schedule.py brought a deadlock back. Undoing line 163 did too; by the listings, oT of cerebras attention's first unit meets o of the second there, but these reruns print no tile.

In the check, another tile on down_head's bank between head.some(22) and head.rest() deadlocked; leaving that bank to down_head until its last use held.

Read before the verdict: src/schedule.py:36-115, src/common/arena.py:1-80, src/bertb/ffn.py:1-60, src/common/arena.py:76-90, src/ebf/kv.py:1-40, src/ebf/front.py:1-60, docs/trainium-docs/programming-models/02-tile.md:44-54.
